# Will this change to a Trainium2 kernel pass its check?

The kernel runs 3 model parts in a row (unet, rnnt, qwen05) on the 8 cores of one Trainium2 chip. It is written with Tile and Bass and kept as a source tree under src/, which a build step joins into one file. The check builds it, runs it in the instruction-level simulator with the race detector on, and compares the outputs with a reference. The source before the change passes.

## The change

~~~diff
--- a/src/common/groupnorm.py
+++ b/src/common/groupnorm.py
@@ -5,30 +5,27 @@
 def stats(k, s, parts, t, first=0):
     for i, part in enumerate(parts):
         s.dve.up(k.nc.vector.bn_stats(out=t.stats[:, first + i, :], in_=part))
-def run(k, s, parts, h, outs, t, gain, bias, func, bank, pending=None):
-    nc, v, w, dve = k.nc, k.nc.vector, t.w, s.dve
+def center(k, ps, x, start, stop):
+    return k.nc.tensor.matmul(ps[0:80, 0:1], lhsT=k.c.centers[:], rhs=x, start=start, stop=stop)
+def run(k, s, parts, h, outs, t, gain, bias, func, banks, pending=False):
+    nc, v, w, dve, (ps, ps2) = k.nc, k.nc.vector, t.w, s.dve, (k.arena.banks(n) for n in banks)
     def then(inst):
         dve.wait(dve, dve.up(inst))
-    mean, var, shifted, scale, shift, dev, spread, root = (w[:, i : i + 1] for i in range(8))
-    ps = k.arena.banks(bank)
+    mean, var, shifted, scale, shift, square, spread, root, steep = (w[:, i : i + 1] for i in range(9))
+    dev, spreads = ps[0:80, 0:1], ps2[0:80, 0:1]
     dve.own()
-    then(v.bn_aggr(out=w[:, 0:2], in_=t.stats[:, 0 : len(parts), :]))
-    if pending is not None:
-        then(v.tensor_add(mean, mean, pending))
-    s.pe.wait(dve, dve.n)
-    dve.wait(s.pe, s.pe.up(nc.tensor.matmul(ps[0:80, 0:1], lhsT=k.c.centers[:], rhs=mean, start=True, stop=True)))
-    then(v.tensor_copy(dev, ps[0:80, 0:1]))
-    s.pe.wait(dve, dve.up(v.scalar_tensor_tensor(out=var, in0=dev, scalar=dev, in1=var, op0=ALU.mult, op1=ALU.add)))
-    done = s.pe.up(nc.tensor.matmul(ps[0:80, 1:2], lhsT=k.c.groups[:], rhs=var, start=True, stop=True))
+    s.pe.wait(dve, dve.up(v.bn_aggr(out=w[:, 0:2], in_=t.stats[:, 0 : len(parts), :])))
+    dve.wait(s.pe, s.pe.up(center(k, ps, mean, start=not pending, stop=True)))
+    nc.tensor.matmul(spreads, lhsT=k.c.groups[:], rhs=var, start=True, stop=False)
+    s.pe.wait(dve, dve.up(v.tensor_scalar(out=square, in0=dev, scalar1=dev, scalar2=None, op0=ALU.mult)))
+    done = s.pe.up(nc.tensor.matmul(spreads, lhsT=k.c.groups[:], rhs=square, start=False, stop=True))
     then(v.tensor_sub(shifted, mean, dev))
-    if pending is not None:
-        then(v.tensor_sub(shifted, shifted, pending))
     dve.wait(s.pe, done)
-    s.pool.wait(dve, dve.up(v.tensor_scalar(out=spread, in0=ps[0:80, 1:2], scalar1=EPS, scalar2=None, op0=ALU.add)))
+    s.pool.wait(dve, dve.up(v.tensor_scalar(out=spread, in0=spreads, scalar1=EPS, scalar2=None, op0=ALU.add)))
+    then(v.tensor_mul(steep, shifted, gain))
     dve.wait(s.pool, roots.inverse(k, s, root, spread))
-    then(v.tensor_mul(scale, root, gain))
-    n = dve.up(v.scalar_tensor_tensor(out=shift, in0=shifted, scalar=scale, in1=bias, op0=ALU.mult, op1=ALU.subtract, reverse1=True))
-    s.act.wait(dve, n)
+    dve.up(v.scalar_tensor_tensor(out=shift, in0=steep, scalar=root, in1=bias, op0=ALU.mult, op1=ALU.subtract, reverse1=True))
+    s.act.wait(dve, dve.up(v.tensor_mul(scale, root, gain)))
     if func == mybir.ActivationFunctionType.Identity:
         dve.own()
         last = dve.up(v.tensor_scalar(out=outs.pop(), in0=parts[-1], scalar1=scale, scalar2=shift, op0=ALU.mult, op1=ALU.add))
--- a/src/unet/conv.py
+++ b/src/unet/conv.py
@@ -1,14 +1,17 @@
 from src.unet import config as cf
 def uses(w, h, pair):
     return dict(pe=[w, *h, pair])
-def emit(k, s, w, h, pair):
+def emit(k, s, w, h, pair, x=None):
+    if x is not None:
+        for b in range(2):
+            k.nc.tensor.matmul(pair[0:80, b, 0 : cf.HALF], lhsT=k.c.ident[0:80, 0:80], rhs=x[:, b * cf.HALF : (b + 1) * cf.HALF], start=True, stop=False)
     parts = [(t, j, b) for t in range(cf.KT - 1) for j in (1, 0, 2) for b in range(2)] + [(cf.KT - 1, j, b) for b in range(2) for j in (1, 0, 2)]
     done = []
     for n, (t, j, b) in enumerate(parts):
         lo, hi = b * cf.HALF, b * cf.HALF + cf.HALF
         lo, hi = (max(lo, 1), hi) if j == 0 else (lo, min(hi, cf.T - 1)) if j == 2 else (lo, hi)
         out = pair[0:80, b, lo - b * cf.HALF : hi - b * cf.HALF]
-        mm = k.nc.tensor.matmul(out, lhsT=w[:, j, t, :], rhs=h[t][:, lo + j - 1 : hi + j - 1], start=n < 2, stop=(t, j) == (cf.KT - 1, 2))
+        mm = k.nc.tensor.matmul(out, lhsT=w[:, j, t, :], rhs=h[t][:, lo + j - 1 : hi + j - 1], start=n < 2 and x is None, stop=(t, j) == (cf.KT - 1, 2))
         if n == 0:
             k.stream.open(mm)
         if (t, j) == (cf.KT - 1, 2):
--- a/src/unet/norms.py
+++ b/src/unet/norms.py
@@ -6,8 +6,8 @@
 from src.common import turn
 from src.unet import config as cf
 from src.unet import conv
-ALU, ACTF = mybir.AluOpType, mybir.ActivationFunctionType
-BANK = 2
+ACTF = mybir.ActivationFunctionType
+BANKS = (2, 3)
 def halves(t):
     return [t[:, 0 : cf.HALF], t[:, cf.HALF : cf.T]]
 def banks(pair):
@@ -19,40 +19,40 @@
     if cf.FILL[n]:
         fill.run(k, k.arena.pairs[2], p.zeros, cf.FILL[n])
 def open_section(k, p, source, turned=()):
-    small = [*p.norm, *k.arena.over(BANK), k.c.groups, k.c.centers]
+    small = [*p.norm, *k.arena.over(*BANKS), k.c.groups, k.c.centers]
     return order.section(k, pe=[*small, *turned], dve=[*small, *source], pool=[p.w, k.c.neg_half], act=[p.w, *source])
-def convolved(k, p, source, w, h, pair):
-    return open_section(k, p, [pair, *source], conv.uses(w, h, pair)["pe"])
+def convolved(k, p, w, h, pair, n, x=None):
+    return open_section(k, p, [pair], [*conv.uses(w, h, pair)["pe"], p.pend[n], *([k.c.ident, x] if x else [])])
+def normed(k, s, p, w, h, pair, n, out, gain, bias, func, x=None):
+    groupnorm.center(k, k.arena.banks(BANKS[0]), p.pend[n][:], start=True, stop=False)
+    for b, done in enumerate(conv.emit(k, s, w, h, pair, x)):
+        s.dve.wait(s.pe, done)
+        groupnorm.stats(k, s, [banks(pair)[b]], p, b)
+    groupnorm.run(k, s, banks(pair), out, halves(out), p, p.col[gain], p.col[bias], func, BANKS, pending=True)
 def first(k, p):
     pair = k.arena.pairs[0]
     ps = turn.view(pair[:, 0, :], 80, cf.T)
-    with open_section(k, p, [pair, p.pend], [*p.rows, k.c.ident]) as s:
+    with open_section(k, p, [pair, *p.pend], [*p.rows, k.c.ident]) as s:
         groupnorm.stats(k, s, halves(ps), p)
-        s.dve.wait(s.dve, columns.to_columns(k, s, p.cols[:], [rows[:] for rows in p.rows], BANK))
-        s.dve.up(k.nc.vector.tensor_add(p.pend[:], p.col["b_c1c"], p.col["time"]))
-        groupnorm.run(k, s, halves(ps), p.h[0], halves(p.h[0]), p, p.col["g_r1"], p.col["b_r1"], ACTF.Silu, BANK)
+        s.dve.wait(s.dve, columns.to_columns(k, s, p.cols[:], [rows[:] for rows in p.rows], BANKS[0]))
+        s.dve.up(k.nc.vector.tensor_add(p.pend[0][:], p.col["b_c1c"], p.col["time"]))
+        s.dve.up(k.nc.vector.tensor_copy(p.pend[1][:], p.col["b_c2c"]))
+        s.dve.up(k.nc.vector.tensor_add(p.pend[2][:], p.col["b_c2c"], p.col["b_o"]))
+        groupnorm.run(k, s, halves(ps), p.h[0], halves(p.h[0]), p, p.col["g_r1"], p.col["b_r1"], ACTF.Silu, BANKS)
     send(k, p, 0)
     with order.section(k, dve=[pair, p.x]) as s:
         s.dve.up(k.nc.vector.tensor_copy(p.x[:], ps))
 def second(k, p, pair):
-    with convolved(k, p, [p.pend], p.w1, p.every[0], pair) as s:
-        for b, done in enumerate(conv.emit(k, s, p.w1, p.every[0], pair)):
-            s.dve.wait(s.pe, done)
-            groupnorm.stats(k, s, [banks(pair)[b]], p, b)
-        groupnorm.run(k, s, banks(pair), p.h[1], halves(p.h[1]), p, p.col["g_r2"], p.col["b_r2"], ACTF.Silu, BANK, pending=p.pend[:])
+    with convolved(k, p, p.w1, p.every[0], pair, 0) as s:
+        normed(k, s, p, p.w1, p.every[0], pair, 0, p.h[1], "g_r2", "b_r2", ACTF.Silu)
     send(k, p, 1)
 def third(k, p, pair, beside):
-    with convolved(k, p, [p.x, p.res], p.w2, p.every[1], pair) as s:
-        for b, done in enumerate(conv.emit(k, s, p.w2, p.every[1], pair)):
-            s.dve.wait(s.pe, done)
-            part = halves(p.x)[b]
-            s.dve.wait(s.dve, s.dve.up(k.nc.vector.scalar_tensor_tensor(
-                out=part, in0=banks(pair)[b], scalar=p.col["b_c2c"], in1=part, op0=ALU.add, op1=ALU.add)))
-            groupnorm.stats(k, s, [part], p, b)
-        groupnorm.run(k, s, halves(p.x), p.h[0], halves(p.h[0]), p, p.col["g_at"], p.col["b_at"], ACTF.Identity, BANK)
-        s.act.up(k.nc.scalar.activation(
-            out=p.res[:].rearrange("c r (n s) -> c n r s", s=16), in_=p.x[:].rearrange("c (n r s) -> c n r s", n=6, s=16),
-            func=ACTF.Identity, bias=p.col["b_o"], scale=1.0))
+    with convolved(k, p, p.w2, p.every[1], pair, 1, p.x) as s:
+        normed(k, s, p, p.w2, p.every[1], pair, 1, p.h[0], "g_at", "b_at", ACTF.Identity, p.x)
     send(k, p, 2, beside)
+    with order.section(k, act=[pair, p.res, p.pend[2]]) as s:
+        for b, part in enumerate(banks(pair)):
+            out = p.res[:].rearrange("c r (n s) -> c n r s", s=16)[:, 3 * b : 3 * b + 3, :, :]
+            s.act.up(k.nc.scalar.activation(out=out, in_=part.rearrange("c (n r s) -> c n r s", n=3, s=16), func=ACTF.Identity, bias=p.pend[2][:], scale=1.0))
     k.x.scatter([(cf.RESID, p.resid_d[:, :], p.res[:])], "R c S t -> S (R c) t")
 
--- a/src/unet/plan.py
+++ b/src/unet/plan.py
@@ -16,9 +16,9 @@
         self.rows = [put(f"u_rows{i}", [n, 80], BF16) for i, n in enumerate(cf.SPLIT)]
         self.qrows = put("u_qrows", [3, 128], BF16)
         self.cols, self.qcols = put("u_cols", [80, 10], F32), put("u_qcols", [128, 3], F32)
-        self.bq8, self.pend = put("u_bq8", [128, 2], F32), put("u_pend", [80, 1], F32)
-        self.stats, self.w = put("u_stats", [80, 2, 6], F32), put("u_w", [80, 8], F32)
-        self.x = put("u_x", [80, 768], F32)
+        self.bq8, self.pend = put("u_bq8", [128, 2], F32), [put(f"u_pend{i}", [80, 1], F32) for i in range(3)]
+        self.stats, self.w = put("u_stats", [80, 2, 6], F32), put("u_w", [80, 16], F32)
+        self.x = put("u_x", [80, 768], BF16)
         self.h = [put("u_h0", [80, 768], BF16), second]
         gathers = (put, k.arena.region("unet gathers"))
         self.every = [[place(f"u_every{n}{t}", [128, 768], BF16) for t in range(5)] for n, place in enumerate(gathers)]
~~~

## Review

The change reworks groupnorm.run, conv.emit, norms.py and plan.py so that pending biases and the residual x enter through matmuls. Which files make up src/, so that the arena, order and roots code can be located?

~~~text
$ wc -l src/*
    1 src/NAME
  206 src/build.py
   56 src/common/arena.py
   65 src/common/attend.py
    8 src/common/columns.py
   24 src/common/consts.py
   35 src/common/exchange.py
   12 src/common/fill.py
   38 src/common/groupnorm.py
   29 src/common/kernel.py
    7 src/common/matmul.py
   62 src/common/order.py
    3 src/common/roots.py
   60 src/common/stream.py
    9 src/common/turn.py
    6 src/main.py
   19 src/qwen05/config.py
   31 src/qwen05/down.py
   25 src/qwen05/fold.py
   43 src/qwen05/heads.py
   42 src/qwen05/layer.py
   34 src/qwen05/load.py
   19 src/qwen05/mixed.py
   69 src/qwen05/norm.py
   56 src/qwen05/plan.py
   53 src/qwen05/project.py
   42 src/qwen05/tables.py
   42 src/qwen05/up.py
   13 src/rnnt/config.py
   12 src/rnnt/down.py
   28 src/rnnt/first.py
   24 src/rnnt/layer.py
   23 src/rnnt/load.py
   79 src/rnnt/lstm.py
   29 src/rnnt/plan.py
   42 src/rnnt/project.py
   35 src/rnnt/up.py
   77 src/schedule.py
   18 src/shards.py
   13 src/unet/config.py
   16 src/unet/conv.py
    6 src/unet/enter.py
   29 src/unet/heads.py
   24 src/unet/layer.py
   31 src/unet/leave.py
   33 src/unet/load.py
   57 src/unet/norms.py
   41 src/unet/plan.py
   51 src/unet/project.py
 1777 total
~~~

The listing shows src/common/order.py, arena.py, roots.py and groupnorm.py among the files. How does order.section guard tiles across engines, and how do wait, up and own keep their counts?

~~~text
$ cat -n src/common/order.py | sed -n '1,62p'
1	from contextlib import contextmanager
2	class Line:
3	    def __init__(self, tc, engine, name):
4	        self.engine, self.sem, self.n = engine, tc.alloc_semaphore(name), 0
5	    def up(self, inst):
6	        inst.then_inc(self.sem, 1)
7	        self.n += 1
8	        return self.n
9	    def wait(self, other, n):
10	        if n > 0:
11	            self.engine.wait_ge(other.sem, n)
12	    def own(self):
13	        self.wait(self, self.n)
14	class Lines:
15	    def __init__(self, tc):
16	        nc = tc.nc
17	        self.pe, self.act, self.dve = Line(tc, nc.tensor, "pe"), Line(tc, nc.scalar, "act"), Line(tc, nc.vector, "dve")
18	        self.pool = Line(tc, nc.gpsimd, "pool")
19	        self.early = []
20	    def finished(self, line, n, *tensors):
21	        self.early.append((line, n, tensors))
22	def look(k, name):
23	    nc, t = k.nc, k.c.looks[name]
24	    if name == "act":
25	        nc.scalar.copy(t[0:1, 0:1], t[0:1, 4:5])
26	    else:
27	        (nc.vector if name == "dve" else nc.gpsimd).memset(t[0:1, 0:1], 0.0)
28	@contextmanager
29	def section(k, **uses):
30	    done, lines = {}, k.lines
31	    lines.early = []
32	    for name in uses:
33	        getattr(lines, name).n = 0
34	    with k.tc.tile_critical(done=done):
35	        for name in sorted(set(uses) - {"pe"}) if "pe" in uses else ():
36	            uses[name] = [*uses[name], k.c.looks[name]]
37	            look(k, name)
38	        yield lines
39	        for line, n, tensors in [(getattr(lines, e), getattr(lines, e).n, t) for e, t in uses.items()] + lines.early:
40	            done.setdefault((line.sem, n), []).extend(t[:] for t in tensors)
41	def joined(k, *stages):
42	    uses = {}
43	    for stage in stages:
44	        for line, tensors in stage.uses().items():
45	            uses[line] = uses.get(line, []) + tensors
46	    with section(k, **uses) as s:
47	        for stage in stages:
48	            stage.emit(s)
49	    for stage in stages:
50	        stage.send()
51	class Stage:
52	    def __init__(self, k):
53	        self.k = k
54	    def uses(self):
55	        return {}
56	    def send(self):
57	        pass
58	class Table(Stage):
59	    def __init__(self, k, func):
60	        self.k, self.func = k, func
61	    def emit(self, s):
62	        self.k.table(self.func)
~~~

order.py lines 29 to 40 show that a section resets each named line's count, runs inside tile_critical, and ends with done mapping (semaphore, count) to that engine's tensors. The residual x now accumulates in PSUM with the convolution, and the centred pending bias with the centred mean in bank 2. In the unchanged norms.py, which sections and sends surround first, second and third?

~~~text
$ cat -n src/unet/norms.py | sed -n '1,57p'
1	from concourse import mybir
2	from src.common import columns
3	from src.common import fill
4	from src.common import groupnorm
5	from src.common import order
6	from src.common import turn
7	from src.unet import config as cf
8	from src.unet import conv
9	ALU, ACTF = mybir.AluOpType, mybir.ActivationFunctionType
10	BANK = 2
11	def halves(t):
12	    return [t[:, 0 : cf.HALF], t[:, cf.HALF : cf.T]]
13	def banks(pair):
14	    return [pair[0:80, b, 0 : cf.HALF] for b in range(2)]
15	def send(k, p, n, beside=lambda: None):
16	    x = n % 2
17	    k.x.gather([(cf.KT * x + t, out[:], p.h[x][t :: cf.KT, :]) for t, out in enumerate(p.every[x])], "R p t -> S (R p) t")
18	    beside()
19	    if cf.FILL[n]:
20	        fill.run(k, k.arena.pairs[2], p.zeros, cf.FILL[n])
21	def open_section(k, p, source, turned=()):
22	    small = [*p.norm, *k.arena.over(BANK), k.c.groups, k.c.centers]
23	    return order.section(k, pe=[*small, *turned], dve=[*small, *source], pool=[p.w, k.c.neg_half], act=[p.w, *source])
24	def convolved(k, p, source, w, h, pair):
25	    return open_section(k, p, [pair, *source], conv.uses(w, h, pair)["pe"])
26	def first(k, p):
27	    pair = k.arena.pairs[0]
28	    ps = turn.view(pair[:, 0, :], 80, cf.T)
29	    with open_section(k, p, [pair, p.pend], [*p.rows, k.c.ident]) as s:
30	        groupnorm.stats(k, s, halves(ps), p)
31	        s.dve.wait(s.dve, columns.to_columns(k, s, p.cols[:], [rows[:] for rows in p.rows], BANK))
32	        s.dve.up(k.nc.vector.tensor_add(p.pend[:], p.col["b_c1c"], p.col["time"]))
33	        groupnorm.run(k, s, halves(ps), p.h[0], halves(p.h[0]), p, p.col["g_r1"], p.col["b_r1"], ACTF.Silu, BANK)
34	    send(k, p, 0)
35	    with order.section(k, dve=[pair, p.x]) as s:
36	        s.dve.up(k.nc.vector.tensor_copy(p.x[:], ps))
37	def second(k, p, pair):
38	    with convolved(k, p, [p.pend], p.w1, p.every[0], pair) as s:
39	        for b, done in enumerate(conv.emit(k, s, p.w1, p.every[0], pair)):
40	            s.dve.wait(s.pe, done)
41	            groupnorm.stats(k, s, [banks(pair)[b]], p, b)
42	        groupnorm.run(k, s, banks(pair), p.h[1], halves(p.h[1]), p, p.col["g_r2"], p.col["b_r2"], ACTF.Silu, BANK, pending=p.pend[:])
43	    send(k, p, 1)
44	def third(k, p, pair, beside):
45	    with convolved(k, p, [p.x, p.res], p.w2, p.every[1], pair) as s:
46	        for b, done in enumerate(conv.emit(k, s, p.w2, p.every[1], pair)):
47	            s.dve.wait(s.pe, done)
48	            part = halves(p.x)[b]
49	            s.dve.wait(s.dve, s.dve.up(k.nc.vector.scalar_tensor_tensor(
50	                out=part, in0=banks(pair)[b], scalar=p.col["b_c2c"], in1=part, op0=ALU.add, op1=ALU.add)))
51	            groupnorm.stats(k, s, [part], p, b)
52	        groupnorm.run(k, s, halves(p.x), p.h[0], halves(p.h[0]), p, p.col["g_at"], p.col["b_at"], ACTF.Identity, BANK)
53	        s.act.up(k.nc.scalar.activation(
54	            out=p.res[:].rearrange("c r (n s) -> c n r s", s=16), in_=p.x[:].rearrange("c (n r s) -> c n r s", n=6, s=16),
55	            func=ACTF.Identity, bias=p.col["b_o"], scale=1.0))
56	    send(k, p, 2, beside)
57	    k.x.scatter([(cf.RESID, p.resid_d[:, :], p.res[:])], "R c S t -> S (R c) t")
~~~

norms.py line 56 sends before the scatter. The change takes banks 2 and 3 by k.arena.over(*BANKS) and by banks(n) for the second statistic. In arena.py, does over accept several banks, and what tile does banks(n) return?

~~~text
$ cat -n src/common/arena.py | sed -n '1,56p'
1	from concourse import mybir
2	F32, BF16 = mybir.dt.float32, mybir.dt.bfloat16
3	BYTES = {F32: 4, BF16: 2}
4	BANK = 512
5	KB = 1024
6	SIZE = 207 * KB + 512
7	REGIONS = {
8	    "consts": (0, 1.75),
9	    "tables": (1.75, 11.25),
10	    "unet out": (11.25, 12.5),
11	    "unet weights": (12.5, 27.5),
12	    "rnnt rows": (12.5, 15.25),
13	    "qwen first": (15.25, 22.5),
14	    "rnnt weights": (27.5, 109),
15	    "unet gathers": (54, 62),
16	    "unet convs": (62, 68.5),
17	    "qwen weights 1": (27.5, 70.5),
18	    "qwen half 0": (70.75, 97.75),
19	    "qwen shared": (97.75, 109),
20	    "qwen half 1": (109, 141.5),
21	    "unet work": (109, 145.5),
22	    "rnnt work": (109, 141.5),
23	    "rnnt vectors": (145.5, 151.5),
24	    "rnnt state": (165.5, 166.25),
25	    "rnnt out": (22.5, 27.5),
26	    "unet slots": (151.75, 161.75),
27	    "qwen weights 0": (162, 205),
28	    "zeros": (162, 164),
29	    "unet more": (164, 165.5),
30	    "angles": (205, 207.5),
31	    "qwen slots": (162, 190),
32	}
33	class Arena:
34	    def __init__(self, tc):
35	        self.nc = tc.nc
36	        self.slab = self.nc.alloc_sbuf_tensor("arena", [128, SIZE], mybir.dt.uint8)
37	        self.base = self.nc.sbuf_base - SIZE
38	        sizes = {0: 2, 2: 1, 3: 1, 4: 2, 6: 2}
39	        self.psum = {n: self.nc.alloc_psum_tensor(f"banks{n}", [128, count, BANK], F32) for n, count in sizes.items()}
40	        self.pairs = {n // 2: self.psum[n] for n in (0, 4, 6)}
41	    def banks(self, n):
42	        return self.psum[n][:, 0, :] if n in self.psum else self.psum[n - 1][:, 1, :]
43	    def over(self, *banks):
44	        return [t for n, t in self.psum.items() if not banks or {n, n + t.shape[1] - 1} & set(banks)]
45	    def region(self, name):
46	        return Region(self, *(int(kb * KB) for kb in REGIONS[name]))
47	class Region:
48	    def __init__(self, arena, at, end):
49	        self.arena, self.at, self.end = arena, at, end
50	    def __call__(self, name, shape, dtype):
51	        size = BYTES[dtype]
52	        for n in shape[1:]:
53	            size *= n
54	        at, self.at = self.at, self.at + -(-size // 32) * 32
55	        assert at % 32 == 0 and self.at <= self.end, (name, self.at / KB, self.end / KB)
56	        return self.arena.nc.alloc_sbuf_tensor_at(name, list(shape), dtype, offset=self.arena.base + at)
~~~

arena.py line 44 accepts several banks. In layer.py, what pair does third receive and what does beside do?

~~~text
$ cat -n src/unet/layer.py | sed -n '1,24p'
1	from src.unet import enter
2	from src.unet import heads
3	from src.unet import leave
4	from src.unet import norms
5	def run(k, p, during, ahead):
6	    pairs = k.arena.pairs
7	    enter.run(k, p)
8	    norms.first(k, p)
9	    def beside(stage):
10	        k.stream.early = 1
11	        during(stage)
12	        k.stream.early = 0
13	    beside("conv1")
14	    norms.second(k, p, pairs[0])
15	    beside("conv2")
16	    norms.third(k, p, pairs[3], lambda: during("norm3"))
17	    k.table("Exp")
18	    heads.run(k, p)
19	    during("heads")
20	    leave.residual(k, p)
21	    during("residual")
22	    leave.run(k, p, *ahead())
23	def send(k, p):
24	    leave.send(k, p)
~~~

layer.py lines 14 and 16 give second pairs[0] and third pairs[3], with during("norm3") as beside, which now falls between the convolution in pairs[3] and the new residual read. What does norm3 emit in schedule.py?

~~~text
$ cat -n src/schedule.py | sed -n '1,77p'
1	from src.common import fill
2	from src.common.kernel import Kernel
3	from src.qwen05 import config as qwen_config
4	from src.qwen05 import layer as qwen_layer
5	from src.qwen05 import load as qwen_load
6	from src.qwen05 import norm as qwen_norm
7	from src.qwen05 import plan as qwen_plan
8	from src.qwen05 import tables as qwen_tables
9	from src.rnnt import layer as rnnt_layer
10	from src.rnnt import load as rnnt_load
11	from src.rnnt import plan as rnnt_plan
12	from src.unet import layer as unet_layer
13	from src.unet import load as unet_load
14	from src.unet import plan as unet_plan
15	def run(tc, ins, outs):
16	    k = Kernel(tc, ins, outs)
17	    u, r, q = unet_plan.Plan(k), rnnt_plan.Plan(k), qwen_plan.Plan(k)
18	    w = [qwen_plan.Weights(k, i) for i in range(2)]
19	    send, beside = k.stream.send, k.stream.beside
20	    def in_unet(stage):
21	        if stage == "conv1":
22	            send(unet_load.second(k, u) + [by_sp] + rnnt_load.w_in(k, r, 1, 2))
23	            beside(values + rnnt_load.first(k, r))
24	            qwen_tables.fixed(k, q)
25	        elif stage == "norm3":
26	            rnnt_layer.prepare(k, r)
27	        elif stage == "conv2":
28	            send(rnnt_load.w_in(k, r, 2, 5))
29	            beside(qwen_load.vectors(k, q))
30	        elif stage == "heads":
31	            send(unet_load.fourth(k, u) + rnnt_load.second(k, r)[:1])
32	        elif stage == "residual":
33	            send(rnnt_load.second(k, r)[1:] + rnnt_load.third(k, r))
34	    def ahead():
35	        calls = rnnt_layer.ahead(k, r)
36	        gates.append(k.stream.opened)
37	        return calls, [r.w_back, r.state0, *k.arena.over(4)]
38	    def in_qwen(i, stage):
39	        if stage == "start":
40	            qwen_tables.angles(k, q)
41	            fill.run(k, k.arena.pairs[2], r.w_in, qwen_config.FILL)
42	        elif i == 0 and stage == "project b":
43	            send(qwen_load.up(k, w[0], 0))
44	        elif i == 0 and stage == "up a":
45	            send(qwen_load.down(k, w[0], 0) + qwen_load.projections(k, w[1], 1))
46	        elif i == 0 and stage == "up b":
47	            send(qwen_load.gate(k, w[1], 1))
48	        elif i == 1 and stage == "project a":
49	            send(qwen_load.mixed(k, w[1], 1, 0) + qwen_load.mixed(k, w[1], 1, 1))
50	        elif i == 1 and stage == "project b":
51	            send(qwen_load.up(k, w[1], 1))
52	            k.rows(1, enumerate(q.out1))
53	        elif i == 1 and stage == "up a":
54	            send(qwen_load.down(k, w[1], 1))
55	    with tc.manual_schedule(), k.x.open(u.shared + q.shared):
56	        send(unet_load.first(k, u) + rnnt_load.w_in(k, r, 0, 1))
57	        beside(unet_load.rows(k, u)[1])
58	        by_sp, alike, values = unet_load.third(k, u)
59	        beside(alike)
60	        k.table("Silu")
61	        gates = []
62	        unet_layer.run(k, u, in_unet, ahead)
63	        send(qwen_load.mixed(k, w[0], 0, 0) + qwen_load.mixed(k, w[0], 0, 1), gates * 2)
64	        k.table("Sigmoid")
65	        gates = rnnt_layer.steps(k, r, u.y, u.yrows, u.yout)
66	        unet_layer.send(k, u)
67	        send(qwen_load.gate(k, w[0], 0, 0, 3) + rnnt_load.fourth(k, r) + qwen_load.projections(k, w[0], 0) + qwen_load.gate(k, w[0], 0, 3), gates)
68	        k.table("Exp")
69	        qwen_tables.vectors(k, q)
70	        rnnt_layer.mlp(k, r, u.yrows)
71	        k.x.arrive(hold=True)
72	        k.store(0, u.slots, range(6))
73	        qwen_norm.first(k, q, r.yrows, r)
74	        qwen_layer.run(k, q, w, in_qwen)
75	        k.behind_sends()
76	        for h in q.halves:
77	            k.rows(2, zip(h.tiles, h.slots), k.nc.scalar if h.g else None)
~~~

schedule.py lines 25 and 26 answer it: norm3 is rnnt_layer.prepare. What does rnnt_layer.prepare run?

~~~text
$ cat -n src/rnnt/layer.py | sed -n '1,24p'
1	from src.common import fill
2	from src.common import order
3	from src.rnnt import config as cf
4	from src.rnnt import down
5	from src.rnnt import first
6	from src.rnnt import lstm
7	from src.rnnt import project
8	from src.rnnt import up
9	def ahead(k, p):
10	    return first.ahead(k, p, cf.AHEAD)
11	def prepare(k, p):
12	    first.prepare(k, p)
13	def steps(k, p, y, yrows, yout):
14	    return lstm.run(k, p, y, yrows, yout)
15	def mlp(k, p, yrows):
16	    project.seed(k, p, yrows)
17	    parts = {}
18	    for uses in (project.uses(k, p), up.uses(k, p), down.uses(k, p), dict(pe=[p.w_in])):
19	        for line, tensors in uses.items():
20	            parts[line] = parts.get(line, []) + tensors
21	    with order.section(k, **parts) as s:
22	        project.emit(k, s, p)
23	        fill.emit(k, k.arena.banks(6), p.w_in, cf.FILL)
24	        down.emit(k, s, p, up.emit(k, s, p))
~~~

layer.py line 12 passes on to first.prepare. Which PSUM banks and SBUF tiles does rnnt/first.py's prepare touch, and on which engines?

~~~text
$ cat -n src/rnnt/first.py | sed -n '1,28p'
1	from src.common import columns
2	from src.common import order
3	from src.common import turn
4	from src.rnnt import config as cf
5	from src.rnnt import lstm
6	BANK = 6
7	def prepare(k, p):
8	    v, psum, banks = k.nc.vector, k.arena.over(BANK), k.arena.banks
9	    with order.section(k, pe=[p.rows, *p.hc, k.c.ident, *psum], dve=[p.cols, p.seed, p.state0, p.cell, *psum]) as s:
10	        for rows, out, bank in ((p.hc[0], p.state0[:], BANK), (p.hc[1], p.cell[:].rearrange("p t s -> p (t s)"), BANK + 1)):
11	            s.dve.wait(s.pe, s.pe.up(turn.blocks(k, banks(bank), [rows[:, m * 128 : m * 128 + 128] for m in range(cf.KT)], cf.SEQ)))
12	            s.dve.up(v.tensor_copy(out, turn.view(banks(bank), 128, cf.KT * cf.SEQ)))
13	        s.pe.wait(s.dve, s.dve.n)
14	        s.dve.wait(s.dve, columns.to_columns(k, s, p.cols[:], [p.rows[:]], BANK))
15	        at, bias = 0, p.col["b_in"].rearrange("p (g t) -> p g t", t=cf.KT)
16	        for tiles in cf.GROUPS:
17	            for lo, hi in ((0, 2), (3, 4), (2, 3)):
18	                n = (hi - lo) * len(tiles)
19	                s.dve.up(v.tensor_copy(p.seed[:, at : at + n].rearrange("p (g t) -> p g t", t=len(tiles)), bias[:, lo:hi, tiles[0] : tiles[-1] + 1]))
20	                at += n
21	def ahead(k, p, count):
22	    with order.section(k, pe=[p.seed, p.state0, p.w_back, k.c.ident, *k.arena.over(*cf.BANKS)]) as s:
23	        k.stream.open(lstm.seed(k, p))
24	        todo = lstm.first_step(k, p)
25	        for mm in todo[:count]:
26	            last = mm()
27	        s.pe.up(last)
28	    return todo[count:]
~~~

first.py lines 6 to 12 show prepare transposing into banks 6 and 7 and lines 8 and 9 claim the tile over bank 6, which arena.py lines 38 to 40 make pairs[3]. What dtype and extent does turn.blocks write there?

~~~text
$ cat -n src/common/turn.py | sed -n '1,9p'
1	from src.common.arena import BF16
2	def blocks(k, bank, sources, width, at=0):
3	    ps = bank.bitcast(BF16)
4	    for i, src in enumerate(sources):
5	        p, q = src.shape
6	        last = k.nc.tensor.transpose(ps[0:q, at + i * width : at + i * width + p], src, k.c.ident[0:p, 0:p])
7	    return last
8	def view(bank, rows, cols):
9	    return bank.bitcast(BF16)[0:rows, 0:cols]
~~~

turn.py shows BF16 transposes. The extent that prepare writes depends on SEQ and KT. What are their values in rnnt/config.py?

~~~text
$ cat -n src/rnnt/config.py | sed -n '1,13p'
1	C = 640
2	HALF = 320
3	KT = 5
4	SEQ = 16
5	STEPS = 4
6	ROWS = SEQ * STEPS
7	GROUPS = ((0, 1), (2, 3, 4))
8	BANKS = (3, 4, 5)
9	AHEAD = 76
10	UP = 10
11	EPS = 1e-5
12	FILL = 8
13	VECTORS = (("b_in", 20), ("b_mup", 10), ("g_m", 5), ("b_m", 5))
~~~

first.py line 11 writes KT 5 times SEQ 16, 80 BF16 columns, into each of banks 6 and 7. Can roots.inverse touch the steep column beside root while DVE writes it?

~~~text
$ cat -n src/common/roots.py | sed -n '1,3p'
1	from concourse import mybir
2	def inverse(k, s, out, x, at=0):
3	    return s.pool.up(k.nc.gpsimd.tensor_tensor(out=out, in0=x, in1=k.c.neg_half[at : at + x.shape[0], :], op=mybir.AluOpType.pow))
~~~

roots.py line 3 writes out from x and k.c.neg_half, and groupnorm.run passes root and spread for out and x. What are the values of HALF and T in the U-net config, to measure which columns of banks 6 and 7 the residual read covers?

~~~text
$ cat -n src/unet/config.py | sed -n '1,13p'
1	T = 768
2	C = 640
3	OWN = 80
4	KT = 5
5	HALF = 384
6	HEAD = 64
7	LAST = 512
8	MINE = 96
9	STEP_FILL = 1
10	FILL = (4, 3, 1)
11	RESID, MIX, ROWS = 10, 5, 3
12	SPLIT = (4, 6)
13	GAINS = ("g_r1", "b_r1", "b_c1c", "time", "g_r2", "b_r2", "b_c2c", "g_at", "b_at", "b_o")
~~~

config.py gives HALF 384. The residual read thus covers F32 columns 0 to 383 of banks 6 and 7, where prepare wrote 80 BF16 columns, the bytes of F32 columns 0 to 39. What does the check report for the changed kernel?

## Verdict

1. The change accumulates x and the pending bias in PSUM. It also moves the residual read from p.x, before send, to pairs[3], after send(k, p, 2, beside).
2. Before, norms.py lines 53 to 55 read p.x inside third's section, so later writes to PSUM could not matter.
3. Now layer.py line 16 passes pairs[3] and during("norm3"); norms.py line 18 runs it first. schedule.py line 26 leads to first.prepare, whose lines 10 to 12 transpose hc into banks 6 and 7. arena.py lines 38 to 40 make these pairs[3].
4. Weighing most: the tile claims at first.py line 9 and in the new section likely order both accesses, so no race; but that order puts the overwrite first. With KT 5 and SEQ 16, 80 BF16 columns replace F32 columns 0 to 39 of each bank. The residual reads columns 0 to 383, so it takes in foreign bits there.
5. Groupnorm: center first, then bn_aggr, square and steep are ordered by pe and dve counts; the algebra is unchanged. x was BF16 in PSUM (turn.py line 9), so its narrowing loses nothing. roots.py line 3 leaves steep alone.
6. Open: moved "unet work" offsets against later rnnt work tiles, and a PSUM scalar1; both weighed as likely harmless.

Forecast: wrong values.

## The check

~~~text
tile_stack_unet_rnnt_qwen05.py: 47 modules, 1619 lines
Relative error of output 0 in the simulator: 2.839e-01
Relative error of output 1 in the simulator: 3.424e-01
Relative error of output 2 in the simulator: 3.482e-01
E   AssertionError: relative error 2.839481e-01 > 2e-2 in output 0
E   assert 0.2839480595060056 < 0.02
1 failed
~~~

## Finding the cause

The check reports wrong values: relative errors of 2.839e-01, 3.424e-01 and 3.482e-01 against a limit of 2e-2, and no read or race message. What are the exact lines and numbers of third in the changed norms.py?

~~~text
$ cat -n src/unet/norms.py | sed -n '9,58p'
9	ACTF = mybir.ActivationFunctionType
10	BANKS = (2, 3)
11	def halves(t):
12	    return [t[:, 0 : cf.HALF], t[:, cf.HALF : cf.T]]
13	def banks(pair):
14	    return [pair[0:80, b, 0 : cf.HALF] for b in range(2)]
15	def send(k, p, n, beside=lambda: None):
16	    x = n % 2
17	    k.x.gather([(cf.KT * x + t, out[:], p.h[x][t :: cf.KT, :]) for t, out in enumerate(p.every[x])], "R p t -> S (R p) t")
18	    beside()
19	    if cf.FILL[n]:
20	        fill.run(k, k.arena.pairs[2], p.zeros, cf.FILL[n])
21	def open_section(k, p, source, turned=()):
22	    small = [*p.norm, *k.arena.over(*BANKS), k.c.groups, k.c.centers]
23	    return order.section(k, pe=[*small, *turned], dve=[*small, *source], pool=[p.w, k.c.neg_half], act=[p.w, *source])
24	def convolved(k, p, w, h, pair, n, x=None):
25	    return open_section(k, p, [pair], [*conv.uses(w, h, pair)["pe"], p.pend[n], *([k.c.ident, x] if x else [])])
26	def normed(k, s, p, w, h, pair, n, out, gain, bias, func, x=None):
27	    groupnorm.center(k, k.arena.banks(BANKS[0]), p.pend[n][:], start=True, stop=False)
28	    for b, done in enumerate(conv.emit(k, s, w, h, pair, x)):
29	        s.dve.wait(s.pe, done)
30	        groupnorm.stats(k, s, [banks(pair)[b]], p, b)
31	    groupnorm.run(k, s, banks(pair), out, halves(out), p, p.col[gain], p.col[bias], func, BANKS, pending=True)
32	def first(k, p):
33	    pair = k.arena.pairs[0]
34	    ps = turn.view(pair[:, 0, :], 80, cf.T)
35	    with open_section(k, p, [pair, *p.pend], [*p.rows, k.c.ident]) as s:
36	        groupnorm.stats(k, s, halves(ps), p)
37	        s.dve.wait(s.dve, columns.to_columns(k, s, p.cols[:], [rows[:] for rows in p.rows], BANKS[0]))
38	        s.dve.up(k.nc.vector.tensor_add(p.pend[0][:], p.col["b_c1c"], p.col["time"]))
39	        s.dve.up(k.nc.vector.tensor_copy(p.pend[1][:], p.col["b_c2c"]))
40	        s.dve.up(k.nc.vector.tensor_add(p.pend[2][:], p.col["b_c2c"], p.col["b_o"]))
41	        groupnorm.run(k, s, halves(ps), p.h[0], halves(p.h[0]), p, p.col["g_r1"], p.col["b_r1"], ACTF.Silu, BANKS)
42	    send(k, p, 0)
43	    with order.section(k, dve=[pair, p.x]) as s:
44	        s.dve.up(k.nc.vector.tensor_copy(p.x[:], ps))
45	def second(k, p, pair):
46	    with convolved(k, p, p.w1, p.every[0], pair, 0) as s:
47	        normed(k, s, p, p.w1, p.every[0], pair, 0, p.h[1], "g_r2", "b_r2", ACTF.Silu)
48	    send(k, p, 1)
49	def third(k, p, pair, beside):
50	    with convolved(k, p, p.w2, p.every[1], pair, 1, p.x) as s:
51	        normed(k, s, p, p.w2, p.every[1], pair, 1, p.h[0], "g_at", "b_at", ACTF.Identity, p.x)
52	    send(k, p, 2, beside)
53	    with order.section(k, act=[pair, p.res, p.pend[2]]) as s:
54	        for b, part in enumerate(banks(pair)):
55	            out = p.res[:].rearrange("c r (n s) -> c n r s", s=16)[:, 3 * b : 3 * b + 3, :, :]
56	            s.act.up(k.nc.scalar.activation(out=out, in_=part.rearrange("c (n r s) -> c n r s", n=3, s=16), func=ACTF.Identity, bias=p.pend[2][:], scale=1.0))
57	    k.x.scatter([(cf.RESID, p.resid_d[:, :], p.res[:])], "R c S t -> S (R c) t")
~~~

Those lines show the residual section at norms.py lines 53 to 56, after send at line 52, whose line 18 has by then run beside. Does emitting that section after the gather but ahead of beside bring the three errors under the limit?

The assertion names relative error 2.839e-01 in output 0 against 2e-2, with larger errors in outputs 1 and 2. norms.py line 52 calls send, whose line 18 runs beside; layer.py line 16 makes that during("norm3"), and schedule.py line 26 makes it rnnt first.prepare. Its lines 10 to 14 transpose BF16 rows into banks 6 and 7, which are pairs[3], over F32 columns 0 to 39 of each bank. Only then do the new lines 53 to 56 read columns 0 to 383 of both banks into p.res, so 80 of 768 columns of the residual are foreign bits. The change set it off by reading the sum from pairs[3] after send instead of from p.x before it.

~~~diff
--- a/src/unet/norms.py
+++ b/src/unet/norms.py
@@ -49,10 +49,12 @@
 def third(k, p, pair, beside):
     with convolved(k, p, p.w2, p.every[1], pair, 1, p.x) as s:
         normed(k, s, p, p.w2, p.every[1], pair, 1, p.h[0], "g_at", "b_at", ACTF.Identity, p.x)
-    send(k, p, 2, beside)
-    with order.section(k, act=[pair, p.res, p.pend[2]]) as s:
-        for b, part in enumerate(banks(pair)):
-            out = p.res[:].rearrange("c r (n s) -> c n r s", s=16)[:, 3 * b : 3 * b + 3, :, :]
-            s.act.up(k.nc.scalar.activation(out=out, in_=part.rearrange("c (n r s) -> c n r s", n=3, s=16), func=ACTF.Identity, bias=p.pend[2][:], scale=1.0))
+    def residual():
+        with order.section(k, act=[pair, p.res, p.pend[2]]) as s:
+            for b, part in enumerate(banks(pair)):
+                out = p.res[:].rearrange("c r (n s) -> c n r s", s=16)[:, 3 * b : 3 * b + 3, :, :]
+                s.act.up(k.nc.scalar.activation(out=out, in_=part.rearrange("c (n r s) -> c n r s", n=3, s=16), func=ACTF.Identity, bias=p.pend[2][:], scale=1.0))
+        beside()
+    send(k, p, 2, residual)
     k.x.scatter([(cf.RESID, p.resid_d[:, :], p.res[:])], "R c S t -> S (R c) t")
 
~~~

The kernel likely passes: the gather still goes out first, the residual then reads the untouched convolution sum in pairs[3], and prepare's transposes likely wait for that read through the tile claim on banks6. All three relative errors likely fall below 2e-2.

~~~text
tile_stack_unet_rnnt_qwen05.py: 47 modules, 1621 lines
Relative error of output 0 in the simulator: 2.669e-03
Relative error of output 1 in the simulator: 3.640e-03
Relative error of output 2 in the simulator: 4.242e-03
1 passed
~~~

## Why

The changed third in src/unet/norms.py calls send before its residual section reads pairs[3]. send runs beside, which src/unet/layer.py and src/schedule.py make the prepare of src/rnnt/first.py; it transposes BF16 rows into banks 6 and 7, which are pairs[3], over F32 columns 0 to 39 of each, while the residual reads columns 0 to 383. The check reported 2.839e-01 in output 0. With only that section moved ahead of beside, and so also of the fill on pairs[2], output 0 came to 2.669e-03 and the check passed, which isolates the place of the read.

In these runs the kernel passed where every read of what third accumulated in pairs[3] was emitted before prepare's transposes, and failed where the residual's reads of it were emitted after them.

Read before the verdict: src/common/order.py:1-62, src/unet/norms.py:1-57, src/common/arena.py:1-56, src/unet/layer.py:1-24, src/schedule.py:1-77, src/rnnt/layer.py:1-24, src/rnnt/first.py:1-28, src/common/turn.py:1-9, src/rnnt/config.py:1-13, src/common/roots.py:1-3, src/unet/config.py:1-13.
